# Will this change to a Trainium2 kernel pass its check?

The kernel runs 3 model parts in a row (tinyllama, hgrn, minicpm2) on the 8 cores of one Trainium2 chip. It is written with Tile and Bass and kept as a source tree under src/, which a build step joins into one file. The check builds it, runs it in the instruction-level simulator with the race detector on, and compares the outputs with a reference. The source before the change passes.

## The change

~~~diff
--- a/src/minicpm2/plan.py
+++ b/src/minicpm2/plan.py
@@ -17,7 +17,8 @@
 def _past(name):
     def piece(b):
         def fill(ins, t):
-            return [(t[:], ins[name].rearrange("b h (p k) e -> p (b h) (k e)", k=BLOCKS)[:, b : b + STEP])]
+            src = ins[name].rearrange("b h (p k) e -> p (b h) (k e)", k=BLOCKS)
+            return [(t[:, i], src[:, b + i]) for i in range(STEP)]
         return [128, STEP, BLOCKS * 64], fill
     return [piece(b) for b in range(0, SEQS, STEP)]
 def past(cx, name, b, k):
--- a/src/schedule.py
+++ b/src/schedule.py
@@ -14,7 +14,7 @@
 GROUPS = (
     ("mixA", "mixB", "xg1A", "xg1 sums A", "mixC", "xg1B", "xg1 sums B", "xg1C", "xg1 sums C"),
     (
-        "part1A", "y0A", "part1B", "y0 sums A", "part1C", "y0B", "y0 sums B", "zA", "y0C", "y0 sums C", "zB", "xg2A",
+        "part1A", "y0A", "y0 sums A", "part1B", "part1C", "y0B", "y0 sums B", "zA", "y0C", "y0 sums C", "zB", "xg2A",
         "xg2 sums A", "w2T", "xg2B", "zD", "xg2 sums B", "p2T",
     ),
     ("xg2D", "xg2 sums D", "part2A", "p3", "part2B", "part2D", "y2"),
@@ -34,8 +34,8 @@
         cx.stream = Stream(cx, LOADS)
         with tc.manual_schedule(engines=ORDERED):
             start(cx)
-            hgrn(cx, tinyllama(cx))
-            minicpm2(cx)
+            tinyllama(cx)
+            minicpm2(cx, *hgrn(cx))
             cx.exchange.finish()
 def start(cx):
     consts.warm(cx)
@@ -46,7 +46,6 @@
     cx.stream.feed("wgu1", count=4)
     cx.stream.feed("x_own", "own_rows", "bias_o")
     cx.stream.feed("wgu1", count=3)
-    cx.stream.depth = 3
     cx.exchange = Exchange(cx, [[(name, EXCHANGES[name]) for name in group] for group in GROUPS])
 def tinyllama(cx):
     consts.build(cx)
@@ -64,9 +63,7 @@
     some(b, 3)
     up, scale = mlp1.up_by_rows(cx, A, (3, 4, 5)), mlp1.row(cx, A)
     cx.stream.hold(some(up, 1))
-    cx.stream.depth = 4
     cx.stream.feed("wgu1", "wd1")
-    cx.stream.depth = 3
     cx.stream.feed("wg2", "wp2")
     go(b)
     some(up, 6)
@@ -87,17 +84,17 @@
     go(mlp1.down(cx, A, DOWN))
     some(scale, 1)
     up, summed = mlp1.up(cx, C, UP, scale), finish1.reduce(cx, A, 3)
-    for piece in range(3):
-        last = some(up, 1)
+    for piece in range(2):
+        some(up, 1)
         p2.finish_gates(cx, piece)
-    cx.stream.hold(last)
+    cx.stream.hold(some(up, 1))
     some(summed, 1)
-    p2.finish_gates(cx, 3)
-    return summed
-def hgrn(cx, summed):
+    p2.finish_gates(cx, 2)
+    go(summed)
+def hgrn(cx):
     cx.stream.feed("wgu2_rest", "wr2", "wd2")
-    go(mlp1.down(cx, B, DOWN), summed)
-    for piece in (4, 5):
+    go(mlp1.down(cx, B, DOWN))
+    for piece in (3, 4, 5):
         p2.finish_gates(cx, piece)
     go(mlp1.down(cx, C, DOWN))
     gated, summed = gates.run(cx, A, (6, 0, 1, 2, 4)), finish1.reduce(cx, B, 5)
@@ -117,7 +114,7 @@
     scan.along(cx, B)
     scan.send(cx, B, B)
     a, b, last, scale = project2.run(cx, A, A, 3), project2.run(cx, B, B, 4), tail.run(cx, 6, (0, 1)), mlp2.row(cx, A)
-    turning = cache.turn(cx, (3, 7))
+    turning = cache.turn(cx, (2, 5))
     some(a, 2)
     gated = gates.run(cx, C, (5, 6, 0, 1, 2))
     some(gated, 2)
@@ -125,43 +122,46 @@
     scan.along(cx, C)
     for each in stored:
         some(each, 1)
-    some(turning, 4)
     some(last, 1)
     qkv3.prepare(cx)
-    go(*stored)
     some(b, 2)
     scan.send(cx, BODY, C)
+    go(*stored)
     some(scale, 1)
     up = mlp2.up(cx, A, (2, 5), scale)
-    some(up, 3)
-    some(last, 1)
-    cx.stream.feed("v_past", "wr3")
     go(up)
     some(last, 1)
-    go(b, turning)
+    cx.stream.feed("wr3", "v_past")
+    go(b)
     some(last, 1)
-    scale = mlp2.row(cx, B)
-    some(scale, 1)
-    go(mlp2.up(cx, B, (3, 4), scale), last)
-def minicpm2(cx):
+    some(turning, 2)
+    some(last, 1)
+    some(turning, 7)
+    scale = mlp2.row(cx, B, False)
+    go(scale)
+    up = mlp2.up(cx, B, (3, 4))
+    some(up, 2)
+    go(last)
+    return up, turning
+def minicpm2(cx, up, turning):
     asking, scored, mixed, d = qkv3.run(cx), scores.run(cx), mix.run(cx), project2.run(cx, BODY, C, 6)
     some(asking, 1)
+    go(turning)
     some(d, 2)
     go(asking)
     cx.stream.feed("wgu3")
     some(scored, 1)
-    go(d, mlp2.down(cx, A, (4, 5, 7)), scored)
+    go(d, mlp2.down(cx, A, (0, 5, 7)), scored)
     cx.stream.feed("wd3")
     projected, scale = project3.run(cx), mlp2.row(cx, BODY, False)
     go(mixed)
     some(projected, 1)
-    stored = tail.store(cx, (4, 5))
+    stored = tail.store(cx, (0, 5))
     some(stored, 1)
-    some(scale, 1)
-    go(mlp2.up(cx, BODY, (2, 3), scale), mlp2.down(cx, B, (4, 5, 6)), stored, projected)
+    go(up, scale, mlp2.up(cx, BODY, (2, 6)), mlp2.down(cx, B, (3, 4, 5)), stored, projected)
     raised = mlp3.up(cx)
     some(raised, 13)
-    go(mlp2.down(cx, BODY, (4, 5, 6)), raised, mlp3.down(cx))
+    go(mlp2.down(cx, BODY, (2, 3, 6)), raised, mlp3.down(cx))
     for chunk, bank in ((A, 2), (B, 3), (BODY, 1)):
         go(finish2.reduce(cx, chunk, bank))
         finish2.turn(cx, chunk, bank + 3)
~~~

## Review

The diff reorders src/schedule.py heavily: stream depth changes, feeds swapped, bank arguments changed for mlp2.up, mlp2.down and cache.turn, and one group order changed. This look opens src/schedule.py from its start. What do the present call order and the constants above the first hunk show about engines and loads?

~~~text
$ cat -n src/schedule.py | sed -n '1,80p'
1	from concourse import bass, mybir
2	from src.common import arena, consts, matmul, vectors
3	from src.common.chunks import A, ALL, B, BODY, C
4	from src.common.ctx import BF16, F32, Ctx
5	from src.common.exchange import Exchange
6	from src.common.stream import Stream
7	from src.common.weave import run as go, some
8	from src.tinyllama import plan as p1, inputs, qkv as qkv1, attention, project as project1, mlp as mlp1, finish as finish1
9	from src.hgrn import plan as p2, gates, scan, project as project2, mlp as mlp2, tail, finish as finish2
10	from src.minicpm2 import plan as p3, cache, qkv as qkv3, scores, mix, project as project3, mlp as mlp3, finish as finish3
11	LOADS = vectors.LOADS + p1.LOADS + p2.LOADS + p3.LOADS
12	BUFFERS = consts.BUFFERS + p1.BUFFERS + p2.BUFFERS + p3.BUFFERS + [b for load in LOADS for b in load.buffers()]
13	EXCHANGES = p1.EXCHANGES | p2.EXCHANGES | p3.EXCHANGES
14	GROUPS = (
15	    ("mixA", "mixB", "xg1A", "xg1 sums A", "mixC", "xg1B", "xg1 sums B", "xg1C", "xg1 sums C"),
16	    (
17	        "part1A", "y0A", "part1B", "y0 sums A", "part1C", "y0B", "y0 sums B", "zA", "y0C", "y0 sums C", "zB", "xg2A",
18	        "xg2 sums A", "w2T", "xg2B", "zD", "xg2 sums B", "p2T",
19	    ),
20	    ("xg2D", "xg2 sums D", "part2A", "p3", "part2B", "part2D", "y2"),
21	)
22	UP, DOWN = (6, 0, 1, 2), (3, 4, 5)
23	ORDERED = {getattr(mybir.EngineType, e) for e in ("PE", "Activation", "DVE", "Pool", "SP")}
24	def run(tc, ins, outs):
25	    places = arena.solve(BUFFERS)
26	    with tc.tile_pool(name="arena", bufs=1) as sbuf, tc.psum_pool(name="banks", bufs=1) as psum:
27	        cx = Ctx(tc, dict(ins), outs, sbuf, psum, places)
28	        owned = bass.ds((cx.pid % 6) * 256, 256)
29	        cx.ins["hgrn_w_o_own"] = cx.ins["hgrn_w_o"][:, owned]
30	        cx.ins["hgrn_w_o_rows"] = cx.ins["hgrn_w_o"][bass.ds(cx.pid * 192, 192)]
31	        for name in vectors.OWNED:
32	            cx.ins[name + "_own"] = cx.ins[name][owned]
33	        cx.ins["tinyllama_x_own"] = cx.ins["tinyllama_x"][:, bass.ds(cx.pid * 256, 256)]
34	        cx.stream = Stream(cx, LOADS)
35	        with tc.manual_schedule(engines=ORDERED):
36	            start(cx)
37	            hgrn(cx, tinyllama(cx))
38	            minicpm2(cx)
39	            cx.exchange.finish()
40	def start(cx):
41	    consts.warm(cx)
42	    consts.identity(cx, "ident", BF16)
43	    consts.identity(cx, "ident32", F32)
44	    inputs.load(cx)
45	    cx.stream.feed("vec_rows", "wo1")
46	    cx.stream.feed("wgu1", count=4)
47	    cx.stream.feed("x_own", "own_rows", "bias_o")
48	    cx.stream.feed("wgu1", count=3)
49	    cx.stream.depth = 3
50	    cx.exchange = Exchange(cx, [[(name, EXCHANGES[name]) for name in group] for group in GROUPS])
51	def tinyllama(cx):
52	    consts.build(cx)
53	    qkv1.prepare(cx)
54	    matmul.keep_warm(cx, 7168, 4)
55	    woven = attention.run(cx)
56	    some(woven, 1)
57	    vectors.turn(cx)
58	    gates.prepare(cx)
59	    matmul.keep_warm(cx, 2560, 3)
60	    a, b, c = (project1.run(cx, chunk, n) for n, chunk in enumerate(ALL))
61	    cx.stream.hold(some(a, 1))
62	    cx.stream.feed("wgu1", count=2)
63	    go(a, woven)
64	    some(b, 3)
65	    up, scale = mlp1.up_by_rows(cx, A, (3, 4, 5)), mlp1.row(cx, A)
66	    cx.stream.hold(some(up, 1))
67	    cx.stream.depth = 4
68	    cx.stream.feed("wgu1", "wd1")
69	    cx.stream.depth = 3
70	    cx.stream.feed("wg2", "wp2")
71	    go(b)
72	    some(up, 6)
73	    some(scale, 1)
74	    some(up, 3)
75	    go(scale)
76	    scale = mlp1.row(cx, B)
77	    some(up, 2)
78	    some(scale, 1)
79	    some(up, 2)
80	    go(scale, up)
~~~

Lines 1 to 80 of src/schedule.py showed that all five engines are ordered by hand, so call order is engine order, and that arena.solve places BUFFERS. They did not show where the moved banks are used. This look reads lines 81 to 160 of the same file. In what order do the hgrn and minicpm2 stages stand before the change?

~~~text
$ cat -n src/schedule.py | sed -n '81,160p'
81	    up, scale = mlp1.up(cx, B, UP), mlp1.row(cx, C)
82	    some(up, 1)
83	    some(c, 3)
84	    some(up, 1)
85	    go(c, up)
86	    cx.stream.feed("wgu2")
87	    go(mlp1.down(cx, A, DOWN))
88	    some(scale, 1)
89	    up, summed = mlp1.up(cx, C, UP, scale), finish1.reduce(cx, A, 3)
90	    for piece in range(3):
91	        last = some(up, 1)
92	        p2.finish_gates(cx, piece)
93	    cx.stream.hold(last)
94	    some(summed, 1)
95	    p2.finish_gates(cx, 3)
96	    return summed
97	def hgrn(cx, summed):
98	    cx.stream.feed("wgu2_rest", "wr2", "wd2")
99	    go(mlp1.down(cx, B, DOWN), summed)
100	    for piece in (4, 5):
101	        p2.finish_gates(cx, piece)
102	    go(mlp1.down(cx, C, DOWN))
103	    gated, summed = gates.run(cx, A, (6, 0, 1, 2, 4)), finish1.reduce(cx, B, 5)
104	    some(gated, 2)
105	    some(summed, 1)
106	    some(gated, 1)
107	    go(summed, gated)
108	    scan.along(cx, A)
109	    scan.send(cx, A, A)
110	    go(finish1.store(cx, A, (3, 5)))
111	    stored = [finish1.store(cx, chunk, ring) for chunk, ring in ((B, (0, 1)), (C, (2, 5)))]
112	    go(finish1.reduce(cx, C, 3))
113	    gated = gates.run(cx, B, (6, 0, 1, 2, 4))
114	    cx.stream.hold(some(gated, 1))
115	    cx.stream.feed("wq3", "k_past")
116	    go(gated)
117	    scan.along(cx, B)
118	    scan.send(cx, B, B)
119	    a, b, last, scale = project2.run(cx, A, A, 3), project2.run(cx, B, B, 4), tail.run(cx, 6, (0, 1)), mlp2.row(cx, A)
120	    turning = cache.turn(cx, (3, 7))
121	    some(a, 2)
122	    gated = gates.run(cx, C, (5, 6, 0, 1, 2))
123	    some(gated, 2)
124	    go(a, gated)
125	    scan.along(cx, C)
126	    for each in stored:
127	        some(each, 1)
128	    some(turning, 4)
129	    some(last, 1)
130	    qkv3.prepare(cx)
131	    go(*stored)
132	    some(b, 2)
133	    scan.send(cx, BODY, C)
134	    some(scale, 1)
135	    up = mlp2.up(cx, A, (2, 5), scale)
136	    some(up, 3)
137	    some(last, 1)
138	    cx.stream.feed("v_past", "wr3")
139	    go(up)
140	    some(last, 1)
141	    go(b, turning)
142	    some(last, 1)
143	    scale = mlp2.row(cx, B)
144	    some(scale, 1)
145	    go(mlp2.up(cx, B, (3, 4), scale), last)
146	def minicpm2(cx):
147	    asking, scored, mixed, d = qkv3.run(cx), scores.run(cx), mix.run(cx), project2.run(cx, BODY, C, 6)
148	    some(asking, 1)
149	    some(d, 2)
150	    go(asking)
151	    cx.stream.feed("wgu3")
152	    some(scored, 1)
153	    go(d, mlp2.down(cx, A, (4, 5, 7)), scored)
154	    cx.stream.feed("wd3")
155	    projected, scale = project3.run(cx), mlp2.row(cx, BODY, False)
156	    go(mixed)
157	    some(projected, 1)
158	    stored = tail.store(cx, (4, 5))
159	    some(stored, 1)
160	    some(scale, 1)
~~~

The first part of src/schedule.py named mlp2 as src/hgrn/mlp.py, whose up, down and row calls the diff gives new bank numbers, a late row and a call without scale. This look opens that module from its start. Which PSUM banks, tiles and vectors do up, row and down take, and what happens when scale is left out?

~~~text
$ cat -n src/hgrn/mlp.py | sed -n '1,75p'
1	from src.common import glu, matmul, norm, pipeline
2	from src.common.ctx import BF16, F32
3	from src.hgrn.config import D, KT, OWNERS
4	def row(cx, whole, on_pool=True):
5	    return norm.gathered_row(cx, cx["sums_allxg2" + whole.name][:OWNERS], D, "row4", (7,), whole.name, on_pool)
6	def up(cx, part, ring, scale=()):
7	    x, n = cx["xg2_all" + part.name], part.n
8	    hid = cx.tile("hid2", [128, 4, n], BF16, part.name)
9	    ktiles = [(k, x[:, k // 2, (k % 2) * n : (k % 2) * n + n]) for k in range(KT)]
10	    for i in (0, 2):
11	        ps = cx.bank([128, 2, 2, n], F32, ring)
12	        for j in range(2):
13	            for side in range(2):
14	                at = side * 512 + (i + j) * 128
15	                last = matmul.accumulate(cx, [(ps[:, j, side], lambda k, at=at: cx.stream.ktile("wgu2", k, "wgu2_rest")[:, at : at + 128])], ktiles)
16	            if j == 0:
17	                yield last
18	        for _ in scale:
19	            pass
20	        glu.gated(cx, ps[:], cx["row4" + part.name][:], hid[:, i : i + 2, :])
21	        yield last
22	def down(cx, part, ring):
23	    hid, n = cx["hid2" + part.name], part.n
24	    out = cx.tile("part2", [128, 8, 2, n], BF16, part.name)
25	    cx.nc.gpsimd.memset(out[:, OWNERS:], 0.0)
26	    def weights(s, m, k):
27	        at = s * 256 + m * 128
28	        return cx.stream.ktile("wd2", k)[:, at : at + 128]
29	    used = [hid, *cx.stream.arrived["wd2"]]
30	    pipeline.sums(cx, "down2", [128, 2, n], ring, OWNERS, [(k, hid[:, k, :]) for k in range(4)], weights, used, (out, lambda s: out[:, s]))
31	    yield
32	    _send(cx, part, out)
33	    yield
34	def _send(cx, part, out):
35	    recv = cx["recv2" + part.name]
36	    cx.exchange.send("part2" + part.name, [(recv[:], out[:].rearrange("p s m t -> p s (m t)"), "R p S f -> S p R f")], form="rearrange")
~~~

Lines 4 to 33 of src/hgrn/mlp.py showed that row uses bank 7 and tile row4, up writes hid2 and reads wgu2, wgu2_rest, xg2_all and row4, and an absent scale merely drives no row. Lines 119 to 158 of src/schedule.py showed the old order. This look opens src/hgrn/plan.py, imported as p2. With what lifetimes are these tiles placed?

~~~text
$ cat -n src/hgrn/plan.py | sed -n '1,80p'
1	from src.common import replicated, vectors
2	from src.common.chunks import A, B, BODY
3	from src.common.ctx import ALU, BF16, F32
4	from src.common.stream import Load, by_columns, by_ktiles
5	from src.hgrn.config import KT
6	BUFFERS = [
7	    ("half_bias", 8, "in", "gatesB"), ("ones_row", 256, "in", "mix"),
8	    ("row3", 512, "gatesA", "gatesB", 2), ("gate_pre", 512, "gatesA", "gatesB", 2), ("gate_tanh", 512, "gatesA", "gatesB", 2),
9	    ("keep", 512, "gatesA", "proj2", 4), ("leave", 512, "gatesA", "gatesB", 2), ("feed", 512, "gatesA", "proj2", 4),
10	    ("lift2", 512, "gatesA", "gatesB", 2), ("side2", 256, "gatesA", "proj2", 4), ("trail", 512, "gatesA", "proj2", 4),
11	    ("z", 256, "gatesA", "mix", 6), ("z_fullA", 2048, "upA", "proj2"), ("z_halfA", 2304, "upA", "proj2"),
12	    ("z_fullB", 2048, "upA", "proj2"), ("z_halfB", 2304, "upA", "proj2"), ("w2T", 576, "gatesB", "qkv3"), ("w2T_all", 4608, "upA", "tail"), ("p2T", 576, "tail", "scores"), ("p2T_all", 4608, "upA", "qkv3"),
13	    ("z_fullD", 1664, "upA", "mix"), ("z_halfD", 1888, "upA", "mix"),
14	    ("xn2", 1024, "gatesA", "up3", 4), ("xg2", 512, "gatesA", "mix", 4), ("xg2_allA", 4096, "upA", "tail"), ("xg2_allB", 4096, "upA", "scores"),
15	    ("x2T", 1152, "tail", "qkv3"), ("h2T", 576, "tail", "tail"), ("hidT", 192, "tail", "tail"), ("sqT", 576, "tail", "up3", 2), ("lifted", 96, "tail", "tail"), ("roots", 96, "tail", "tail"), ("xg2_allD", 3328, "qkv3", "proj3"),
16	    ("row4", 512, "gatesB", "proj3", 4), ("hid2", 1024, "gatesB", "up3", 4),
17	    ("part2", 4096, "tail", "up3", 3), ("y1T", 576, "qkv3", "up3"), ("y1_rows", 3072, "qkv3", "mix"),
18	    ("recv2A", 4096, "qkv3", "up3"), ("recv2B", 4096, "qkv3", "up3"), ("recv2D", 3328, "qkv3", "up3"),
19	    ("y1", 1536, "proj2", "fin3"), 
20	]
21	def rows_192(name):
22	    def fill(ins, t):
23	        src = ins[name]
24	        whole = src.rearrange("(c r) n -> r c n", r=192)
25	        pairs = src.rearrange("(j h r) n -> h r j n", h=2, r=192)
26	        ends = [(t[0:64, 8:12], pairs[0, 128:192]), (t[64:128, 8:12], pairs[1, 128:192])]
27	        return [(t[:, c : c + 2], whole[0:128, c : c + 2]) for c in range(0, 8, 2)] + ends
28	    return [([128, KT, 256], fill)]
29	_gate_up = by_ktiles(KT, 1024, 1, lambda ins: [(0, ins["hgrn_w_mgate"]), (512, ins["hgrn_w_mup"])])
30	LOADS = [
31	    Load("wg2", "proj", "gatesB", by_ktiles(KT, 640, 2, lambda ins: [(0, ins["hgrn_w_f"]), (256, ins["hgrn_w_u"]), (448, ins["hgrn_w_y"])])),
32	    Load("wp2", "proj", "mix", rows_192("hgrn_w_o_own")),
33	    Load("wr2", "downB", "tail", replicated.rows("hgrn_w_o_rows")),
34	    Load("wgu2", "downA", "proj3", _gate_up[:7]),
35	    Load("wgu2_rest", "downB", "proj3", _gate_up[7:]),
36	    Load("wd2", "downB", "up3", by_ktiles(4, 1536, 1, lambda ins: by_columns(ins["hgrn_w_mdown"]))),
37	]
38	def finish_gates(cx, piece):
39	    t = cx.stream.arrived["wg2"][piece]
40	    cx.nc.scalar.copy(t[:, :, 192:256], t[:, :, 384:448])
41	    for j in range(2):
42	        cx.nc.vector.tensor_scalar(out=t[:, j], in0=t[:, j], scalar1=vectors.column(cx, "hgrn_g_a", 2 * piece + j), scalar2=None, op0=ALU.mult)
43	def _part(c):
44	    return {
45	        "z": [("z_full", c.name, [128, 8, c.n], BF16), ("z_half", c.name, [128, 9, c.n], BF16)],
46	        "xg2": [("xg2_all", c.name, [128, 8, 2 * c.n], BF16)],
47	        "xg2 sums ": [("sums_all", "xg2" + c.name, [8, c.n], F32)],
48	        "part2": [("recv2", c.name, [128, 8, 2 * c.n], BF16)],
49	    }
50	EXCHANGES = {name + c.name: tiles for c in (A, B, BODY) for name, tiles in _part(c).items()}
51	EXCHANGES |= {name: [(name + "_all", "", [128, 8, 288], BF16)] for name in ("w2T", "p2T")}
~~~

Lines 119 to 158 of src/schedule.py showed that the v_past load, whose fill the diff rewrites in src/minicpm2/plan.py, is fed beside wr3, and that cache.turn is called at line 120. This look opens src/minicpm2/plan.py. How are k_past, v_past and the tiles of the turn placed, and which deaths do they name?

~~~text
$ cat -n src/minicpm2/plan.py | sed -n '1,80p'
1	from src.common import replicated
2	from src.common.ctx import BF16
3	from src.common.stream import Load, by_ktiles
4	from src.minicpm2.config import BLOCKS, KT, PAIRS, SEQS
5	BUFFERS = [
6	    ("kT3", PAIRS * 642 * 2, "tail", "scores"),
7	    ("h3", KT * 24 * 2, "qkv3", "qkv3"), ("flat3", 1280, "qkv3", "qkv3"), ("angles3", 128, "proj2", "qkv3"),
8	    ("rot3", 1024, "qkv3", "qkv3", 3), ("turned3", 512, "qkv3", "qkv3"), ("new_v", 128, "proj2", "mix"),
9	    ("qz", 1880, "proj2", "scores"), ("own3", 48, "proj2", "mix"), ("spread3", 48, "mix", "mix"),
10	    ("weights3", 1284, "scores", "mix"), ("pT3", 720, "mix", "mix"), ("p_new", 144, "proj2", "mix"),
11	    ("m4", 768, "mix", "mix"), ("mA", 48, "mix", "fin3"), ("mB", 48, "mix", "fin3"),
12	    ("p3", 576, "mix", "fin3"), ("p3_all", 4608, "qkv3", "up3"), ("x4", 576, "proj3", "fin3"),
13	    ("h4", KT * 24 * 2, "proj3", "up3"), ("side3", 960, "up3", "up3"), ("hid3", 960, "up3", "up3"), ("hidT3", 192, "up3", "up3"),
14	    ("part3", 768, "up3", "fin3"), ("y2", 768, "fin3", "fin3"), ("recv3", 6144, "qkv3", "fin3"), ("landing", 12288, "qkv3", "fin3"), ("y1_own", 1536, "mix", "fin3"),
15	]
16	STEP = 3
17	def _past(name):
18	    def piece(b):
19	        def fill(ins, t):
20	            return [(t[:], ins[name].rearrange("b h (p k) e -> p (b h) (k e)", k=BLOCKS)[:, b : b + STEP])]
21	        return [128, STEP, BLOCKS * 64], fill
22	    return [piece(b) for b in range(0, SEQS, STEP)]
23	def past(cx, name, b, k):
24	    return cx.stream.arrived[name][b // STEP][:, b % STEP, k * 64 : k * 64 + 64]
25	def _down(ins, t):
26	    w = ins["minicpm2_w_down"].rearrange("(k p) n -> p k n", p=120)
27	    return [(t[:, k, at : at + 512], w[:, k, at : at + 512]) for k in range(4) for at in range(0, 1536, 512)]
28	LOADS = [
29	    Load("k_past", "gatesB", "tail", _past("minicpm2_k_past")),
30	    Load("wq3", "gatesB", "qkv3", by_ktiles(KT, 320, 4, lambda ins: [(at, ins["minicpm2_w_" + x]) for at, x in ((0, "q"), (192, "k"), (256, "v"))])),
31	    Load("v_past", "tail", "mix", _past("minicpm2_v_past")),
32	    Load("wr3", "tail", "proj3", replicated.rows("minicpm2_w_o")),
33	    Load("wgu3", "scores", "up3", by_ktiles(KT, 960, 1, lambda ins: [(0, ins["minicpm2_w_gate"]), (480, ins["minicpm2_w_up"])])),
34	    Load("wd3", "mix", "up3", [([120, 4, 1536], _down)]),
35	]
36	EXCHANGES = {
37	    "p3": [("p3_all", "", [128, 8, 288], BF16)],
38	    "y2": [("recv3", "", [128, 8, 384], BF16), ("landing", "", [128, 8, 768], BF16)],
39	}
~~~

The printed lines of src/schedule.py showed stream.feed, hold and depth driving the loads, and the diff deletes three depth settings and moves one feed call, that of v_past and wr3. This look searches src for the stream code and the arena's sharing rules. Where is depth read?

~~~text
$ grep -rnE 'depth|def (feed|hold|ktile|solve|past|turn|bank|tile)\b|class (Stream|Load)|\.free|release' src
src/minicpm2/plan.py:23:def past(cx, name, b, k):
src/minicpm2/cache.py:5:def turn(cx, ring):
src/schedule.py:49:    cx.stream.depth = 3
src/schedule.py:67:    cx.stream.depth = 4
src/schedule.py:69:    cx.stream.depth = 3
src/common/ctx.py:11:    def tile(self, name, shape, dtype, chunk=""):
src/common/ctx.py:25:    def bank(self, shape, dtype, ring):
src/common/arena.py:6:def solve(buffers):
src/common/stream.py:4:class Load:
src/common/stream.py:15:class Stream:
src/common/stream.py:17:        self.cx, self.turn, self.gate, self.depth = cx, 0, None, RING
src/common/stream.py:21:    def feed(self, *names, count=None):
src/common/stream.py:26:    def hold(self, instruction):
src/common/stream.py:33:            semaphore, queue = self.ring[self.turn % self.depth], cx.nc.sync
src/common/stream.py:48:    def ktile(self, name, k, *more):
src/common/vectors.py:28:def turn(cx):
src/common/exchange.py:25:        self.free = list(self.cc.sems)
src/common/exchange.py:37:        self.free_sources(*list(self.unread)[: max(len(self.unread) - loose, 0)])
src/common/exchange.py:45:    def hold(self, instruction):
src/common/exchange.py:53:        cc, arrived, read = self.cc, self.free.pop(), self.free.pop()
src/common/exchange.py:67:        cx, cc, arrived = self.cx, self.cc, [self.free.pop() for _ in parts]
src/tinyllama/inputs.py:28:def turn(cx, t):
src/tinyllama/mlp.py:52:        cx.exchange.free_sources("part1A")
src/hgrn/finish.py:8:def turn(cx, part, bank):
~~~

The search placed depth in src/common/stream.py lines 15 to 33, solve in src/common/arena.py and tile and bank in src/common/ctx.py, without their rules. In src/hgrn/plan.py xg2_allB ends at scores, and in src/minicpm2/plan.py k_past ends at tail, while up B and turn now run later. This search prints src/common/stream.py. How are load semaphores chosen?

~~~text
$ grep -rnE 'arena\.py|^(from|class|def|    |RING|PHASES|STAGES|[A-Z_]+ =).*|^[)\]}].*' src/common/stream.py
1:from concourse import mybir
2:from src.common.ctx import BF16
3:RING = 6
4:class Load:
5:    def __init__(self, name, first, last, pieces, aside=False):
6:        self.name, self.first, self.last, self.pieces, self.aside = name, first, last, pieces, aside
7:    def buffers(self):
8:        out = []
9:        for i, (shape, *_) in enumerate(self.pieces):
10:            size = 2
11:            for n in shape[1:]:
12:                size *= n
13:            out.append((f"{self.name}.{i}", size, self.first, self.last))
14:        return out
15:class Stream:
16:    def __init__(self, cx, loads):
17:        self.cx, self.turn, self.gate, self.depth = cx, 0, None, RING
18:        self.loads = {load.name: load for load in loads}
19:        self.arrived = {load.name: [] for load in loads}
20:        self.ring = [cx.tc.alloc_semaphore(f"weights{i}") for i in range(RING)]
21:    def feed(self, *names, count=None):
22:        for name in names:
23:            todo = self.loads[name].pieces[len(self.arrived[name]) :]
24:            for shape, fill, *prepare in todo[:count]:
25:                self._start(name, shape, fill, *prepare)
26:    def hold(self, instruction):
27:        self.gate = instruction
28:    def _start(self, name, shape, fill, prepare=None):
29:        cx, aside = self.cx, self.loads[name].aside
30:        if aside:
31:            semaphore, queue = cx.tc.alloc_semaphore(f"aside {name}{len(self.arrived[name])}"), cx.nc.scalar
32:        else:
33:            semaphore, queue = self.ring[self.turn % self.depth], cx.nc.sync
34:            self.turn += 1
35:        tile = cx.tile(f"{name}.{len(self.arrived[name])}", shape, BF16)
36:        parts = fill(cx.ins, tile)
37:        if prepare is not None:
38:            prepare(cx.nc, tile)
39:        with cx.tc.tile_critical(name="load", done={(semaphore, 16 * len(parts)): [tile]}):
40:            section = cx.tc.active_crit_inst
(65 lines in all)
~~~

Lines 15 to 39 of src/common/stream.py showed a ring of six semaphores, indexed modulo depth, and a critical section per piece with a done count of sixteen for each part; deaths were not shown. The BUFFERS table reaches arena.solve. This search prints src/common/arena.py. How are offsets chosen, and may xg2_allB share bytes with a buffer beginning at mix?

~~~text
$ grep -rnE '.*' src/common/arena.py
1:import random
2:from src.common.timeline import STAGE
3:LIMIT = 207 * 1024
4:ALIGN = 32
5:TRIES = 4000
6:def solve(buffers):
7:    rows = []
8:    for name, size, first, last, *slots in buffers:
9:        step, slots = -(-size // ALIGN) * ALIGN, slots[0] if slots else 1
10:        rows.append((step * slots, name, STAGE[first], STAGE[last], step, slots))
11:    assert len({r[1] for r in rows}) == len(rows), "two buffers share a name"
12:    tops = []
13:    for seed in range(TRIES):
14:        shuffle = random.Random(seed)
15:        weight = {r[1]: r[0] * (r[3] - r[2] + 2) * shuffle.uniform(0.4, 1.0) for r in rows}
16:        places, top = _place(sorted(rows, key=lambda r: (-weight[r[1]], r[1])))
17:        if top <= LIMIT:
18:            return places
19:        tops.append(top)
20:    raise AssertionError(f"no room: {min(tops)}; needed by stage {_needed(rows)}")
21:def _place(rows):
22:    placed, places = [], {}
23:    for total, name, first, last, step, slots in rows:
24:        at = 0
25:        for low, high in sorted((o, o + t) for o, t, f, l in placed if f <= last and first <= l):
26:            if at + total <= low:
27:                break
28:            at = max(at, high)
29:        placed.append((at, total, first, last))
30:        places[name] = (at, step, slots)
31:    return places, max(o + t for o, t, _, _ in placed)
32:def _needed(rows):
33:    return {stage: sum(r[0] for r in rows if r[2] <= n <= r[3]) for stage, n in STAGE.items()}
~~~

src/common/arena.py lines 21 to 31 showed that only buffers whose stages overlap are kept apart, so xg2_allB, dead after scores, may share bytes with wd3, m4, p3 or mA from mix; offsets come from a seeded search that prints nothing. Does src/common/ctx.py, holding tile and bank, order such successors behind late readers?

~~~text
$ cat -n src/common/ctx.py | sed -n '1,60p'
1	from concourse import mybir
2	BF16, F32, I32 = mybir.dt.bfloat16, mybir.dt.float32, mybir.dt.int32
3	ALU, ACT = mybir.AluOpType, mybir.ActivationFunctionType
4	BANK = 2048
5	class Ctx:
6	    def __init__(self, tc, ins, outs, sbuf, psum, places):
7	        self.tc, self.nc, self.ins, self.outs = tc, tc.nc, ins, outs
8	        self.sbuf, self.psum, self.places = sbuf, psum, places
9	        self.live, self.turns = {}, {}
10	        self.pid = self.nc.sync.partition_id()
11	    def tile(self, name, shape, dtype, chunk=""):
12	        place = name + chunk if name + chunk in self.places else name
13	        offset, step, slots = self.places[place]
14	        turn = self.turns.get(place, 0)
15	        self.turns[place] = turn + 1
16	        size = 2 if dtype == BF16 else 4
17	        for n in shape[1:]:
18	            size *= n
19	        assert size <= step, f"{name}: {size} bytes in a buffer of {step}"
20	        t = self.sbuf.tile(list(shape), dtype, offset=offset + (turn % slots) * step, name=f"{name}{turn}")
21	        self.live[name + chunk] = t
22	        return t
23	    def __getitem__(self, name):
24	        return self.live[name]
25	    def bank(self, shape, dtype, ring):
26	        turn = self.turns.get(ring, 0)
27	        self.turns[ring] = turn + 1
28	        return self.psum.tile(list(shape), dtype, offset=ring[turn % len(ring)] * BANK, name=f"bank{ring[turn % len(ring)]}")
~~~

Lines 11 to 28 of src/common/ctx.py showed each tile and bank placed at an explicit offset, with turns counted by place or ring, and no explicit wait or release, so ordering rests with Tile. This search of docs looks for how an overlapping later tile is treated. Does it wait for later-issued readers of the earlier tile, or overwrite it?

~~~text
$ grep -rnE 'overlap|offset=|same (bytes|address)|releas|deadlock|last use' docs
(library or docs, not printed)
~~~

The docs search pointed to docs/trainium-docs/programming-models/02-tile.md line 29, which defers offset tiles to its own section and does not itself say what happens to late readers. This search of that page gathers its offset rules. Is a read of the earlier tile after an overlapping tile was allocated refused, waited for, or left to read foreign bytes?

~~~text
$ grep -rnE '[Tt]ile offsets|offset.*(tile|wait)|overlapp|earlier tile|older tile|new tile|stale|cycle|[Dd]eadlock|manual_schedule.*(order|wait)' docs/trainium-docs/programming-models/02-tile.md
(library or docs, not printed)
~~~

Line 48 of that page showed that Tile makes a later tile's first write wait for the last use of tiles written earlier on its bytes; line 206 showed that, in a region ordered by hand, the compile reports a deadlock where an instruction needs a slot freed only by a later one of its own engine. Line 156 of src/schedule.py runs mixed before up B's new second half. This look opens src/minicpm2/mix.py. Which mix-stage tiles are written there, and what later work consumes them?

~~~text
$ cat -n src/minicpm2/mix.py | sed -n '1,60p'
1	from src.common import transpose
2	from src.common.ctx import ALU, BF16, F32
3	from src.minicpm2.config import BLOCKS, ROWS, SEQS
4	from src.minicpm2.plan import past
5	def run(cx):
6	    nc, p, new_v = cx.nc, cx["weights3"], cx["new_v"]
7	    ps = cx.bank([128, BLOCKS, ROWS], BF16, (0,))
8	    for k in range(BLOCKS):
9	        transpose.to_bank(cx, ps[:, k, :], [(0, p[:, k * 128 : k * 128 + 128])])
10	    spread = cx.tile("spread3", [ROWS, SEQS], BF16)
11	    nc.vector.tensor_tensor(out=spread[:], in0=cx["own3"][:], in1=p[:, 640:641].to_broadcast([ROWS, SEQS]), op=ALU.mult)
12	    new = cx.bank([SEQS, ROWS], BF16, (1,))
13	    transpose.to_bank(cx, new, [(0, spread[:])])
14	    pT, p_new = cx.tile("pT3", [128, BLOCKS, ROWS], BF16), cx["p_new"]
15	    nc.vector.tensor_copy(pT[:], ps[:])
16	    nc.scalar.copy(p_new[:SEQS], new[:])
17	    yield
18	    out = cx["mixed3"]
19	    for q in range(6):
20	        for k in range(BLOCKS + 1):
21	            for i in range(4):
22	                b = 4 * q + i
23	                weights, values = (pT[:, k], past(cx, "v_past", b, k)) if k < BLOCKS else (p_new, new_v[:])
24	                nc.tensor.matmul(out[32 * i : 32 * i + 3, q, :], lhsT=weights[:, 3 * b : 3 * b + 3], rhs=values, start=k == 0, stop=k == BLOCKS)
25	    yield
26	    _turn(cx, out)
27	def _turn(cx, out):
28	    nc = cx.nc
29	    m4 = cx.tile("m4", [128, 6, 64], BF16)
30	    nc.vector.tensor_copy(m4[:], out[:])
31	    ps = cx.bank([64, 6, 128], BF16, (0,))
32	    for q in range(6):
33	        transpose.to_bank(cx, ps[:, q, :], [(0, m4[:, q, :])])
34	    mA, mB = cx.tile("mA", [128, SEQS], BF16), cx.tile("mB", [64, SEQS], BF16)
35	    for g, to in enumerate((mA[0:64], mA[64:128], mB[:])):
36	        src = ps[:].rearrange("p q (i r) -> p q i r", r=32)[:, :, :, g]
37	        nc.vector.tensor_copy(to.rearrange("p (q i) -> p q i", i=4), src)
~~~

src/minicpm2/mix.py lines 27 to 37 showed DVE copies filling m4, mA and mB, and m4 read by transposes before mA and mB are filled. Shared bytes between these and xg2_allB, whose last matmuls the change puts later, were not computed. Line 206 describes the case of one engine, while a cycle through these tiles would span DVE and likely PE. Does the check on the changed kernel stop on that cycle?

## Verdict

1. The change lets the second half of mlp2.up for B run after go(mixed), and lets cache.turn finish after some(asking, 1). It also keeps the stream depth at 6 and moves banks.
2. Before, line 145 of src/schedule.py finished up B ahead of minicpm2. src/hgrn/plan.py line 14 accordingly ends xg2_allB at scores.
3. src/common/arena.py lines 21 to 31 let a buffer that begins at mix take those bytes. src/minicpm2/plan.py lines 10 to 12 begin pT3, m4, mA, mB and p3 there; line 34 begins wd3.
4. Tile makes the first write of such a tile wait for the last use of xg2_allB. In src/hgrn/mlp.py lines 9 to 15 that use is a matmul accumulation issued in the second half, after mix. src/minicpm2/mix.py lines 28 to 33 fill m4 on DVE and transpose it. If those transposes stand on PE, as is likely, they wait for m4, m4 waits for xg2_allB, and its reader stands behind them: a cycle. The build then likely reports a deadlock.
5. Actual offsets were not computed, so the sharing is likely but unproved; this risk weighs most.
6. Still open: k_past ends at tail while turn likely reads it into qkv3; the cache.turn and down bank rings; the depth 6 load ring; the moved y0 sums A group; the split v_past and k_past load, whose done count follows len(parts) in stream.py line 39.

Forecast: deadlock.

## The check

~~~text
tile_stack_tinyllama_hgrn_minicpm2.py: 44 modules, 1650 lines
E   concourse.bass_interp.DeadlockException: Deadlock detected!
E   Tile mA0_4166 (needed by I-4168, InstTensorCopy from src/minicpm2/mix.py:37) is waiting for a slot of tag 'offset=70272 bytes=64 bufs=1 align_bytes=32' of pool 'arena' (bufs=1); live tiles on the bytes of that tag's free slots: xg2_all0_1516.
E   If tiles on the same bytes must be live at the same time, give one of them other bytes, for example with offset= or a larger ring window.
Core 0 deadlocked waiting for tile slot mA0_4166 (space=SB, bytes=8192, tag=Some("offset=70272 bytes=64 bufs=1 align_bytes=32_arena_95")) in I-4168
(cores stuck: [0]; every core's waits and its program are in check.log)
1 failed
~~~

## Finding the cause

The check answered yes: mA at src/minicpm2/mix.py line 37 waits for bytes on which xg2_all0_1516 is live, as arena.solve let mix-stage buffers share them. The kernel's tile name drops the chunk. This search prints src/common/timeline.py, imported by the arena. Which stages stand between scores and proj3, so which death would cover up B's new place?

~~~text
$ grep -rnE '.*' src/common/timeline.py
1:NAMES = (
2:    "in", "attn",
3:    "proj",
4:    "upA", "upB", "downA", "upC",
5:    "downB",
6:    "gatesA",
7:    "gatesB",
8:    "proj2",
9:    "tail",
10:    "qkv3", "scores", "mix", "proj3",
11:    "up3", "fin3",
12:)
13:STAGE = {name: n for n, name in enumerate(NAMES)}
14:FIRST, LAST = NAMES[0], NAMES[-1]
~~~

The check message left open whether k_past, dead after tail in src/minicpm2/plan.py line 29, is also read late, since cache.turn now ends in minicpm2. This search prints src/minicpm2/cache.py, found by the earlier search for turn. Which load does turn read, which tile does it write, and where do its yields stand?

~~~text
$ grep -rnE '.*' src/minicpm2/cache.py
1:from src.common import transpose
2:from src.common.ctx import BF16
3:from src.minicpm2.config import BLOCKS, PAIRS
4:from src.minicpm2.plan import past
5:def turn(cx, ring):
6:    nc = cx.nc
7:    kT = cx.tile("kT3", [128, PAIRS, 642], BF16)
8:    for j in range(PAIRS):
9:        ps = cx.bank([128, BLOCKS * 128], BF16, ring)
10:        for two in range(2):
11:            blocks = [(k * 128, past(cx, "k_past", 2 * j + two, k)) for k in range(BLOCKS)]
12:            transpose.to_bank(cx, ps, blocks, at=two * 64)
13:        (nc.scalar.copy if j % 2 else nc.vector.tensor_copy)(kT[:, j, 0:640], ps[:])
14:        yield
~~~

The message names one tile pair, and a longer life for xg2_allB would reshuffle the arena, so the late turn may meet other tiles. This search prints src/minicpm2/qkv.py, imported as qkv3 in src/schedule.py. Which tiles of stage qkv3 are written before the first yield of run, after which the change places go(turning)?

~~~text
$ grep -rnE '.*' src/minicpm2/qkv.py
1:from src.common import norm, replicated, transpose, vectors
2:from src.common.ctx import ALU, BF16, F32
3:from src.minicpm2.config import D, GROUP, KT, ROWS, SEQS
4:def prepare(cx):
5:    nc = cx.nc
6:    a = cx.tile("angles3", [SEQS, 2, 32], BF16)
7:    for i, name in enumerate(("minicpm2_cos", "minicpm2_sin")):
8:        nc.scalar.dma_start(out=a[:, i, :], in_=cx.ins[name][0].partition_broadcast(SEQS))
9:    nc.gpsimd.memset(cx.tile("qz", [128, 940], BF16)[:], 0.0)
10:    for name, n in (("new_v", 64), ("p_new", ROWS)):
11:        nc.gpsimd.memset(cx.tile(name, [128, n], BF16)[:], 0.0)
12:    own = cx.tile("own3", [ROWS, SEQS], BF16)
13:    nc.gpsimd.memset(own[:], 1.0)
14:    for base, step in ((0, 1), (GROUP - 1, -1)):
15:        nc.gpsimd.affine_select(out=own[:], in_=own[:], compare_op=ALU.is_ge, fill=0.0, base=base, pattern=[[-GROUP * step, SEQS]], channel_multiplier=step)
16:def run(cx):
17:    nc = cx.nc
18:    h, sq = replicated.gained(cx, cx["y1T"][:], vectors.columns(cx, "minicpm2_g_a", KT), "h3")
19:    ps = cx.bank([SEQS, 320], F32, (0,))
20:    for k in range(KT):
21:        last = nc.tensor.matmul(ps[:], lhsT=h[:, k, :], rhs=cx.stream.ktile("wq3", k), start=k == 0, stop=k == KT - 1)
22:    scale = norm.scale_columns(cx, replicated.sums_column(cx, sq, 7)[:], D)
23:    flat = cx.tile("flat3", [SEQS, 5, 2, 32], F32)
24:    nc.vector.tensor_scalar(out=flat[:], in0=ps[:].rearrange("t (h s e) -> t h s e", s=2, e=32), scalar1=scale[:], scalar2=None, op0=ALU.mult)
25:    nc.gpsimd.tensor_copy(cx["new_v"][:SEQS], flat[:, 4].rearrange("t s e -> t (s e)"))
26:    turned = _rotate(cx, flat)
27:    yield last
28:    _place(cx, turned)
29:def _rotate(cx, flat):
30:    nc, a = cx.nc, cx["angles3"]
31:    cos, sin = (a[:, i, :].unsqueeze(1).to_broadcast([SEQS, 8, 32]) for i in range(2))
32:    out = cx.tile("turned3", [SEQS, 4, 2, 32], BF16)
33:    heads = flat[:, 0:4].rearrange("t h s e -> t (h s) e")
34:    straight, crossed = cx.tile("rot3", [SEQS, 4, 2, 32], F32), cx.tile("rot3", [SEQS, 4, 2, 32], F32)
35:    nc.vector.tensor_tensor(out=straight[:].rearrange("t h s e -> t (h s) e"), in0=heads, in1=cos, op=ALU.mult)
36:    nc.vector.tensor_tensor(out=crossed[:].rearrange("t h s e -> t (h s) e"), in0=heads, in1=sin, op=ALU.mult)
37:    nc.vector.tensor_tensor(out=out[:, :, 0], in0=straight[:, :, 0], in1=crossed[:, :, 1], op=ALU.subtract)
38:    nc.vector.tensor_tensor(out=out[:, :, 1], in0=straight[:, :, 1], in1=crossed[:, :, 0], op=ALU.add)
39:    return out
40:def _place(cx, turned):
(50 lines in all)
~~~

Line 157 of src/schedule.py advances projected once before the diff's go(up, ...), so the stage proj3 tiles may be written before up B's last matmul. This search prints src/minicpm2/project.py, imported as project3. Which tiles are written before its first yield, so whether a death at mix would be enough for xg2_allB?

~~~text
$ grep -rnE '.*' src/minicpm2/project.py
1:from src.common import replicated, vectors
2:from src.common.ctx import ALU, BF16
3:from src.minicpm2.config import DEPTH, KT, SEQS
4:def run(cx):
5:    ps = replicated.spread(cx, cx.stream.arrived["wr3"][0], cx["mA"][:], cx["mB"][:], 1)
6:    replicated.send(cx, "p3", ps, DEPTH)
7:    yield
8:    ps = replicated.total(cx, "p3", 1)
9:    x = cx.tile("x4", [128, KT, SEQS], BF16)
10:    cx.nc.vector.tensor_tensor(out=x[:], in0=ps[:], in1=cx["y1T"][:], op=ALU.add)
11:    cx.live["h4"], cx.live["sq4"] = replicated.gained(cx, x[:], vectors.columns(cx, "minicpm2_g_m", KT), "h4")
12:    yield
~~~

src/minicpm2/project.py writes x4 after its first yield, so up B ends before proj3 tiles are written. src/minicpm2/cache.py yields once per pair, so the change leaves late k_past reads after h3, flat3 and rot3. Longer lives need room. This search lists buffers living past tail. Which of them stand at stage qkv3?

~~~text
$ grep -rnE '"[a-zA-Z0-9]+", "?(KEEP|LAST|FIRST|qkv3|scores|mix|proj3|up3|fin3)|LAST\b|SEQS, |SEQS =|PAIRS.*=|^(D|KT|BLOCKS|OWNERS|ROWS)\b.*=' src
src/minicpm2/mix.py:12:    new = cx.bank([SEQS, ROWS], BF16, (1,))
src/minicpm2/config.py:2:D, SEQS, PAST, HEAD, GROUP = 1536, 24, 640, 64, 3
src/minicpm2/config.py:4:KT, OWNERS, PAIRS, BLOCKS = 12, 6, 12, 5
src/minicpm2/config.py:6:ROWS = SEQS * GROUP
src/minicpm2/mlp.py:9:    gate, lift = (cx.bank([SEQS, HIDDEN], F32, (n,)) for n in (4, 5))
src/minicpm2/mlp.py:14:    side, hid = cx.tile("side3", [SEQS, HIDDEN], BF16), cx.tile("hid3", [SEQS, HIDDEN], BF16)
src/minicpm2/mlp.py:27:            nc.tensor.matmul(ps[32 * i : 32 * i + SEQS, :], lhsT=hid[:, k, :], rhs=cx.stream.ktile("wd3", k)[:, i * 384 : i * 384 + 384], start=k == 0, stop=k == 3)
src/minicpm2/plan.py:6:    ("kT3", PAIRS * 642 * 2, "tail", "scores"),
src/minicpm2/plan.py:7:    ("h3", KT * 24 * 2, "qkv3", "qkv3"), ("flat3", 1280, "qkv3", "qkv3"), ("angles3", 128, "proj2", "qkv3"),
src/minicpm2/plan.py:8:    ("rot3", 1024, "qkv3", "qkv3", 3), ("turned3", 512, "qkv3", "qkv3"), ("new_v", 128, "proj2", "mix"),
src/minicpm2/plan.py:9:    ("qz", 1880, "proj2", "scores"), ("own3", 48, "proj2", "mix"), ("spread3", 48, "mix", "mix"),
src/minicpm2/plan.py:10:    ("weights3", 1284, "scores", "mix"), ("pT3", 720, "mix", "mix"), ("p_new", 144, "proj2", "mix"),
src/minicpm2/plan.py:11:    ("m4", 768, "mix", "mix"), ("mA", 48, "mix", "fin3"), ("mB", 48, "mix", "fin3"),
src/minicpm2/plan.py:12:    ("p3", 576, "mix", "fin3"), ("p3_all", 4608, "qkv3", "up3"), ("x4", 576, "proj3", "fin3"),
src/minicpm2/plan.py:13:    ("h4", KT * 24 * 2, "proj3", "up3"), ("side3", 960, "up3", "up3"), ("hid3", 960, "up3", "up3"), ("hidT3", 192, "up3", "up3"),
src/minicpm2/plan.py:14:    ("part3", 768, "up3", "fin3"), ("y2", 768, "fin3", "fin3"), ("recv3", 6144, "qkv3", "fin3"), ("landing", 12288, "qkv3", "fin3"), ("y1_own", 1536, "mix", "fin3"),
src/minicpm2/plan.py:23:    return [piece(b) for b in range(0, SEQS, STEP)]
src/minicpm2/plan.py:31:    Load("wq3", "gatesB", "qkv3", by_ktiles(KT, 320, 4, lambda ins: [(at, ins["minicpm2_w_" + x]) for at, x in ((0, "q"), (192, "k"), (256, "v"))])),
src/minicpm2/plan.py:32:    Load("v_past", "tail", "mix", _past("minicpm2_v_past")),
src/minicpm2/plan.py:33:    Load("wr3", "tail", "proj3", replicated.rows("minicpm2_w_o")),
src/minicpm2/plan.py:34:    Load("wgu3", "scores", "up3", by_ktiles(KT, 960, 1, lambda ins: [(0, ins["minicpm2_w_gate"]), (480, ins["minicpm2_w_up"])])),
src/minicpm2/plan.py:35:    Load("wd3", "mix", "up3", [([120, 4, 1536], _down)]),
src/minicpm2/finish.py:16:        nc.tensor.matmul(ps[32 * i : 32 * i + SEQS, at : at + 128], lhsT=x[:, k], rhs=cx["ident"][:], start=False, stop=False)
src/minicpm2/finish.py:22:        nc.scalar.dma_start(out=cx.outs[2][:, i * 384 : i * 384 + 384], in_=y[32 * i : 32 * i + SEQS, :])
src/minicpm2/qkv.py:6:    a = cx.tile("angles3", [SEQS, 2, 32], BF16)
src/minicpm2/qkv.py:19:    ps = cx.bank([SEQS, 320], F32, (0,))
src/minicpm2/qkv.py:23:    flat = cx.tile("flat3", [SEQS, 5, 2, 32], F32)
src/minicpm2/qkv.py:31:    cos, sin = (a[:, i, :].unsqueeze(1).to_broadcast([SEQS, 8, 32]) for i in range(2))
src/minicpm2/qkv.py:32:    out = cx.tile("turned3", [SEQS, 4, 2, 32], BF16)
src/minicpm2/qkv.py:34:    straight, crossed = cx.tile("rot3", [SEQS, 4, 2, 32], F32), cx.tile("rot3", [SEQS, 4, 2, 32], F32)
src/schedule.py:15:    ("mixA", "mixB", "xg1A", "xg1 sums A", "mixC", "xg1B", "xg1 sums B", "xg1C", "xg1 sums C"),
src/common/consts.py:2:from src.common.timeline import FIRST, LAST
src/common/consts.py:5:    ("ident", 256, FIRST, LAST),
src/common/consts.py:6:    ("ident32", 512, FIRST, LAST),
src/common/consts.py:7:    ("ones32", 512, FIRST, LAST),
src/common/consts.py:8:    ("ones", 2, FIRST, LAST),
src/common/consts.py:9:    ("power", 4, FIRST, LAST),
src/common/consts.py:10:    ("all_ones", 256, FIRST, LAST),
src/common/consts.py:11:    ("warm", 1024, FIRST, LAST),
src/common/consts.py:15:    ("vec", 68 * 4, FIRST, LAST),
(73 lines in all)
~~~

The capped list did not settle whether stage qkv3 has room for k_past; a k_past collision in the new layout therefore stays open. The message names xg2_all alone, and src/common/timeline.py puts proj3 two stages after scores. This patch lengthens xg2_allB to proj3. Does the check then order the build and match the reference?

The message says that mA, written by the copy at src/minicpm2/mix.py line 37, waits for bytes where xg2_all0_1516 is live, likely chunk B. Line 14 of src/hgrn/plan.py ends xg2_allB at scores, so arena.solve could give its bytes to mA, which begins at mix. Before the change, up for B ended at line 145 of src/schedule.py, ahead of minicpm2. The change runs some(up, 2) there and leaves the second half to go(up, scale, ...), written after go(mixed) and some(projected, 1). That half still reads xg2_allB through ktiles in src/hgrn/mlp.py lines 9 to 15. The copy to mA waits for those matmuls, which likely stand behind work that needs mA on PE: a cycle. The placement table was not updated for the longer life.

~~~diff
--- a/src/hgrn/plan.py
+++ b/src/hgrn/plan.py
@@ -11,7 +11,7 @@
     ("z", 256, "gatesA", "mix", 6), ("z_fullA", 2048, "upA", "proj2"), ("z_halfA", 2304, "upA", "proj2"),
     ("z_fullB", 2048, "upA", "proj2"), ("z_halfB", 2304, "upA", "proj2"), ("w2T", 576, "gatesB", "qkv3"), ("w2T_all", 4608, "upA", "tail"), ("p2T", 576, "tail", "scores"), ("p2T_all", 4608, "upA", "qkv3"),
     ("z_fullD", 1664, "upA", "mix"), ("z_halfD", 1888, "upA", "mix"),
-    ("xn2", 1024, "gatesA", "up3", 4), ("xg2", 512, "gatesA", "mix", 4), ("xg2_allA", 4096, "upA", "tail"), ("xg2_allB", 4096, "upA", "scores"),
+    ("xn2", 1024, "gatesA", "up3", 4), ("xg2", 512, "gatesA", "mix", 4), ("xg2_allA", 4096, "upA", "tail"), ("xg2_allB", 4096, "upA", "proj3"),
     ("x2T", 1152, "tail", "qkv3"), ("h2T", 576, "tail", "tail"), ("hidT", 192, "tail", "tail"), ("sqT", 576, "tail", "up3", 2), ("lifted", 96, "tail", "tail"), ("roots", 96, "tail", "tail"), ("xg2_allD", 3328, "qkv3", "proj3"),
     ("row4", 512, "gatesB", "proj3", 4), ("hid2", 1024, "gatesB", "up3", 4),
     ("part2", 4096, "tail", "up3", 3), ("y1T", 576, "qkv3", "up3"), ("y1_rows", 3072, "qkv3", "mix"),
~~~

The arena likely still finds room for all buffers, mA no longer shares bytes with xg2_allB, and the build likely orders the kernel. The outputs likely match the reference. A remaining risk is that the new layout puts a stage qkv3 tile on k_past bytes that turn still reads.

~~~text
tile_stack_tinyllama_hgrn_minicpm2.py: 44 modules, 1650 lines
Relative error of output 0 in the simulator: 5.338e-03
Relative error of output 1 in the simulator: 7.074e-03
Relative error of output 2 in the simulator: 7.241e-03
1 passed
~~~

## Why

The change splits mlp2.up for chunk B in src/schedule.py: some(up, 2) stays in hgrn, and the rest is written after go(mixed) and some(projected, 1), which takes mA. That rest still reads xg2_allB (src/hgrn/mlp.py), which src/hgrn/plan.py ended at scores, so arena.solve could give its bytes to buffers beginning at mix. Tile's scheduler stopped the build: mA, needed by the copy at src/minicpm2/mix.py line 37, waited for bytes where xg2_all0_1516 was live. With xg2_allB ended at proj3, the check passed. The message omits the chunk, and the edit may also have moved other buffers, so the runs do not isolate every step of the cycle.

In these runs, the kernel passed where xg2_allB's planned end covered the written place of up's last reads for B, and failed where those reads came after it.

Read before the verdict: src/schedule.py:1-80, src/schedule.py:81-160, src/hgrn/mlp.py:1-75, src/hgrn/plan.py:1-80, src/minicpm2/plan.py:1-80, src/common/ctx.py:1-60, src/minicpm2/mix.py:1-60.
